# Will this change to a Trainium2 kernel pass its check?

The kernel runs 3 model parts in a row (llama1b, internvit, internlm) on the 8 cores of one Trainium2 chip. It is written with Tile and Bass and kept as a source tree under src/, which a build step joins into one file. The check builds it, runs it in the instruction-level simulator with the race detector on, and compares the outputs with a reference. The source before the change passes.

## The change

~~~diff
--- a/src/common/sections.py
+++ b/src/common/sections.py
@@ -13,7 +13,7 @@
         wide = [*placed, e.banks.tensor[:], *(e.stream.tensors[s][:] for s in sorted(e.stream.touched))]
         for lane in e.lanes:
             if lane.count > before[lane.name]:
-                end = Gate(e.tc, f"{name}_{lane.name}", placed if lane is e.pool else wide)
+                end = Gate(e.tc, f"{name}_{lane.name}", [] if lane is e.pool else wide)
                 lane.wait((lane.sem, lane.count))
                 lane.eng.sem_inc(end.sem, 1)
                 done[end.raise_by(1)] = end.tensors
--- a/src/internvit/attention.py
+++ b/src/internvit/attention.py
@@ -1,15 +1,20 @@
 from src.common.names import AF, AXIS, OP
 def scores(e, u):
-    nc, a, pe, dve = e.nc, e.arena, e.pe, e.dve
+    nc, a, pe = e.nc, e.arena, e.pe
     here = slice(128 * u, 128 * u + 128)
-    top = a.small2[:, 16 + 4 * (u % 2) : 20 + 4 * (u % 2)]
+    e.at["scores2", u] = []
     pe.wait(*(e.at["qkv2", i, u0] for i in (0, 1) for u0 in (0, 2)))
-    dve.wait(e.at.get(("maxT2", u - 2)), e.at.get(("max2", u - 2)))
     for hs, lo, hi in (([0], 0, 512), ([1], 0, 512), ([0, 1], 512, 640)):
         b, w = e.banks.next(pe), hi - lo
         for i, h in enumerate(hs):
             ins = nc.tensor.matmul(out=b.f[:, i * w : (i + 1) * w], lhsT=a.q2T[:, h, here], rhs=a.k2T[:, h, lo:hi], start=True, stop=True)
-        dve.wait(pe.mark(ins))
+        e.at["scores2", u].append((b, pe.mark(ins), hs, lo, w))
+def maxima(e, u):
+    nc, a, dve = e.nc, e.arena, e.dve
+    top = a.small2[:, 16 + 4 * (u % 2) : 20 + 4 * (u % 2)]
+    dve.wait(e.at.get(("maxT2", u - 2)), e.at.get(("max2", u - 2)))
+    for b, m, hs, lo, w in e.at["scores2", u]:
+        dve.wait(m)
         at = (2 if lo else 0) + hs[0]
         b.free = dve.mark(nc.vector.tensor_reduce(out=top[:, at : at + len(hs)], in_=b.f[:, 0 : len(hs) * w].rearrange("p (h n) -> p h n", n=w), axis=AXIS.X, op=OP.max, negate=True))
     dve.wait(b.free, e.at["maxT", 5])
@@ -63,7 +68,7 @@
     for q in range(2):
         b = e.banks.next(pe)
         m = e.at["part2", u, "pe"] = pe.mark(nc.tensor.matmul(out=b.f[:], lhsT=a.mix2T[:, u % 2], rhs=wo[:, 512 * q : 512 * q + 512], start=True, stop=True))
-        lane, copy = e.act, nc.scalar.copy
+        lane, copy = ((e.act, nc.scalar.copy), (e.dve, nc.vector.tensor_copy))[q]
         lane.wait(m)
         b.free = e.at["part2", u, q] = lane.mark(copy(out=a.part2[:, u, 512 * q : 512 * q + 512], in_=b.f[:]))
 def send(e, lo, hi):
--- a/src/internvit/mlp.py
+++ b/src/internvit/mlp.py
@@ -28,7 +28,7 @@
     w = view(e.stream.tensor("w2_down"), [4, 1024])
     pe.wait(e.at["fold", 1], e.at["gelu", min(u, 1), 3])
     part = a.partM[:, (4, 0, 1, 2, 3)[u], :]
-    free = [e.at["r4", "sent"], e.at["r5", "sent"], e.at["values2", 4]]
+    free = [e.at["values2", 4]] if u == 0 else [e.at["r5", "sent"], e.at["r6", "sent"]]
     for q in range(2):
         b = e.banks.next(pe)
         for j in range(4):
--- a/src/llama/attention.py
+++ b/src/llama/attention.py
@@ -1,9 +1,7 @@
 from src.common.names import AF, AXIS, OP
 def scores(e, t):
-    nc, a, pe, dve = e.nc, e.arena, e.pe, e.dve
+    nc, a, pe = e.nc, e.arena, e.pe
     here, n = slice(128 * t, 128 * t + 128), 128 * (t + 1)
-    z = a.z[:, t % 2, :, 64]
-    top = a.small[:, 24 + 8 * (t % 2) : 32 + 8 * (t % 2)]
     pe.wait(e.at["heads", t], e.at["mask"])
     main = min(n, 512)
     per = 512 // main
@@ -11,7 +9,7 @@
     if n > 512:
         tail = n - 512
         groups += [(list(range(h, h + 512 // tail)), 512, n) for h in range(0, 4, 512 // tail)]
-    dve.wait(e.at.get(("maxT", t - 2)))
+    e.at["scores", t] = []
     for hs, lo, hi in groups:
         b, w = e.banks.next(pe), hi - lo
         for i, h in enumerate(hs):
@@ -20,10 +18,18 @@
             ins = nc.tensor.matmul(out=o, lhsT=a.qT[:, h, here], rhs=a.kT[:, lo:hi], start=True, stop=not last)
             if last:
                 ins = nc.tensor.matmul(out=o[:, w - 128 : w], lhsT=a.ident[:], rhs=a.mask[:], start=False, stop=True)
-        dve.wait(pe.mark(ins))
-        dst = z[:, hs[0] : hs[-1] + 1] if n <= 512 else top[:, (4 if lo else 0) + hs[0] : (4 if lo else 0) + hs[-1] + 1]
+        e.at["scores", t].append((b, pe.mark(ins), hs, lo, w))
+def maxima(e, t):
+    nc, a, dve = e.nc, e.arena, e.dve
+    z, top = a.z[:, t % 2, :, 64], a.small[:, 24 + 8 * (t % 2) : 32 + 8 * (t % 2)]
+    wide = t > 3
+    dve.wait(e.at.get(("maxT", t - 2)))
+    for b, m, hs, lo, w in e.at["scores", t]:
+        dve.wait(m)
+        at = (4 if lo else 0) + hs[0]
+        dst = top[:, at : at + len(hs)] if wide else z[:, hs[0] : hs[-1] + 1]
         b.free = dve.mark(nc.vector.tensor_reduce(out=dst, in_=b.f[:, 0 : len(hs) * w].rearrange("p (h n) -> p h n", n=w), axis=AXIS.X, op=OP.max, negate=True))
-    if n > 512:
+    if wide:
         dve.wait(b.free)
         dve.mark(nc.vector.tensor_tensor(out=z, in0=top[:, 0:4], in1=top[:, 4:8], op=OP.min))
     e.at["max", t] = (dve.sem, dve.count)
--- a/src/llama/tail.py
+++ b/src/llama/tail.py
@@ -37,7 +37,7 @@
 def sum_right(e, q):
     nc, a, dve = e.nc, e.arena, e.dve
     cols = slice(512 * (q % 2), 512 * (q % 2) + 512)
-    got = lambda i: e.at[{0: "r0", 1: "r0", 2: "r2", 3: "r2", 4: "r4", 5: "r5", 6: "r5"}[i], "got"]
+    got = lambda i: e.at[{0: "r0", 1: "r0", 2: "r2", 3: "r2", 4: "r4", 5: "r5", 6: "r6"}[i], "got"]
     b = e.banks.next(e.pe)
     pieces = [(0, a.recvR[:, 0, cols], got(0))] if q < 2 else [(t, a.recvR[:, t + 1, cols], got(t + 1)) for t in range(6)]
     dve.wait(rows.gather(e, b, pieces))
--- a/src/schedule.py
+++ b/src/schedule.py
@@ -13,13 +13,13 @@
 from src.internvit import plan as iv_plan
 from src.internvit import tail as iv_tail
 from src.llama import attention, front, middle, mlp, plan, tail
-STEPS = {"F": front.turn, "Q": front.project, "R": front.rotary, "H": front.heads, "S": attention.scores, "M": attention.max_rows,
+STEPS = {"F": front.turn, "Q": front.project, "R": front.rotary, "H": front.heads, "S": attention.scores, "D": attention.maxima, "M": attention.max_rows,
          "T": attention.weights, "V": attention.values, "X": attention.mix_columns, "W": attention.output}
-FIRST = "F0 F1 Q0 R0 F2 Q1 R1 H0 Q2 R2 H1 S0 M0 S1 H2 T0 M1 S2 V0 T1 X0 M2 V1 W0 T2 X1 W1 V2 X2 W2"
-SECOND = "F3 F4 Q3 R3 F5 Q4 R4 H3 Q5 R5 H4 S3 H5 M3 S4 T3 M4 V3 T4 X3 A0 S5 W3 V4 M5 X4 B0 T5 W4 V5 X5 W5"
-IV = {"S": iv_attention.scores, "M": iv_attention.max_rows, "T": iv_attention.weights, "V": iv_attention.values, "X": iv_attention.mix_columns, "W": iv_attention.output,
+FIRST = "F0 Q0 R0 F1 Q1 R1 F2 H0 S0 D0 Q2 R2 H1 M0 S1 D1 T0 H2 S2 V0 X0 M1 T1 D2 W0 V1 X1 M2 T2 W1 V2 X2 F3 W2"
+SECOND = "F4 Q3 R3 F5 Q4 R4 A0 H3 Q5 R5 S3 D3 B0 H4 S4 M3 T3 H5 V3 X3 D4 W3 S5 M4 T4 V4 X4 D5 W4 M5 T5 V5 X5 W5"
+IV = {"S": iv_attention.scores, "D": iv_attention.maxima, "M": iv_attention.max_rows, "T": iv_attention.weights, "V": iv_attention.values, "X": iv_attention.mix_columns, "W": iv_attention.output,
       "R": tail.right, "N": iv_middle.norm, "P": iv_middle.spread}
-ATTEND = "S0 S1 M0 R4 T0 M1 V0 T1 X0 S2 W0 V1 M2 X1 T2 W1 S3 V2 X2 M3 W2 T3 N0 S4 V3 X3 M4 W3 T4 P0 V4 X4 W4 R5"
+ATTEND = "S0 D0 S1 D1 M0 R4 T0 M1 S2 V0 X0 D2 T1 W0 S3 M2 V1 X1 D3 T2 W1 S4 M3 V2 X2 D4 T3 W2 N0 M4 V3 X3 T4 W3 P0 V4 X4 W4 R5 R6"
 def run(tc, ins, outs):
     e = Env(tc, ins, outs)
     nc, a = tc.nc, e.arena
@@ -39,18 +39,19 @@
             if u % 2 == 0:
                 iv_mlp.send(e, u - 1, u + 1)
     store(e, pid, 0, y0)
-    with section(e, "internlm"):
+    with section(e, "internlm_up"):
         lm_mlp.up(e, 0)
         iv_tail.run(e, 1)
         iv_tail.run(e, 2)
         e.exchange.to_rank0("y1", y1, a.y1[0:112, :], [y1, a.y1], [e.at["y1", i] for i in range(3)])
+    store(e, pid, 1, y1)
+    with section(e, "internlm_down"):
         lm_mlp.up(e, 1)
         lm_mlp.down(e, 0)
         lm_mlp.down(e, 1)
         lm_mlp.rows_out(e, 0)
         lm_mlp.rows_out(e, 1)
         e.exchange.to_rank0("y2", y2, a.y2[16:32, :], [y2, a.y2], [e.at["y2", side, q] for side in range(2) for q in range(2)])
-    store(e, pid, 1, y1)
     nc.sync.dma_start(out=outs[2][:, :].rearrange("(c i) n -> c i n", i=16), in_=y2[0:6], cond=pid < 1)
 def llama_attention(e, pid):
     e.stream.want(*plan.loads(e.ins), *iv_plan.loads(e.ins), *lm_plan.loads(e.ins))
@@ -111,8 +112,8 @@
     tail.sum_left(e, 1)
     iv_front.norm(e, 1)
     tail.right(e, 1)
+    iv_front.spread(e, 1)
     tail.send_right(e, 0, 2)
-    iv_front.spread(e, 1)
     tail.right(e, 2)
     tail.right(e, 3)
     tail.send_right(e, 2, 4)
@@ -122,27 +123,23 @@
     iv_front.value_rows(e)
     for step in ATTEND.split():
         IV[step[0]](e, int(step[1]))
-        if step == "R4":
-            tail.send_right(e, 4, 5)
-        if step == "W0":
-            iv_attention.send(e, 0, 1)
-        if step == "W2":
-            iv_attention.send(e, 1, 3)
-        if step == "W4":
-            e.stream.release("w2_qkvo", e.at["part2", 4, "pe"], e.at["qkv2", 1])
-            iv_attention.send(e, 3, 5)
-            e.exchange.credit("part2 free", [a.h3Tb[:]], [e.at[o, "sent"] for o in ("o20", "o21", "o23")])
+        if step in ("R4", "R5", "R6"):
+            i = int(step[1])
+            tail.send_right(e, i, i + 1)
+        if step in ("W0", "W2", "W4"):
+            u = int(step[1])
+            iv_attention.send(e, max(u - 1, 0), u + 1)
+    e.stream.release("w2_qkvo", e.at["part2", 4, "pe"], e.at["qkv2", 1])
+    e.exchange.credit("part2 free", [a.h3Tb[:]], [e.at[o, "sent"] for o in ("o20", "o21", "o23")])
+    e.exchange.credit("hid free", [a.h4T[:], a.recv4[:]], [e.at["down"]])
 def internvit_middle(e, y0):
     a = e.arena
     iv_middle.norm(e, 1)
     iv_mlp.up(e, 0)
     e.nc.scalar.preload_act_table_set("natural_log_exp_and_others")
-    tail.right(e, 6)
+    iv_middle.spread(e, 1)
     for j in range(0, 8, 2):
-        e.stream.release(("w_down", j), e.at["down"])
-    tail.send_right(e, 5, 7)
-    e.exchange.credit("hid free", [a.h4T[:], a.recv4[:]], [e.at["down"]])
-    iv_middle.spread(e, 1)
+        e.stream.release(("w_down", j), e.at["down"], e.at["h31", "got"])
     iv_mlp.down(e, 0)
     iv_mlp.send(e, 0, 1)
     for q in (2, 3, 0, 1):
~~~

## Review

The change moves waits, splits scores from maxima, empties the tensor list of the pool lane's gate at section end, and reorders sends. The change edits src/common/sections.py. Which lanes and semaphores does a Gate tie at a section's end?

~~~text
$ cat -n src/common/sections.py | sed -n '1,60p'
1	from contextlib import contextmanager
2	from src.common.lanes import Gate
3	@contextmanager
4	def section(e, name):
5	    before = {lane.name: lane.count for lane in e.lanes}
6	    e.gates.clear()
7	    e.stream.touched.clear()
8	    e.arena.touched.clear()
9	    done = {}
10	    with e.tc.tile_critical(name=name, done=done):
11	        yield
12	        placed = [t[:] for t in e.arena.touched.values()]
13	        wide = [*placed, e.banks.tensor[:], *(e.stream.tensors[s][:] for s in sorted(e.stream.touched))]
14	        for lane in e.lanes:
15	            if lane.count > before[lane.name]:
16	                end = Gate(e.tc, f"{name}_{lane.name}", placed if lane is e.pool else wide)
17	                lane.wait((lane.sem, lane.count))
18	                lane.eng.sem_inc(end.sem, 1)
19	                done[end.raise_by(1)] = end.tensors
20	        for g in e.gates:
21	            if all(lane.seen.get(g.sem.num, 0) < g.count for lane in e.lanes):
22	                done[g.sem, g.count] = [t[:] for t in g.tensors]
~~~

src/common/sections.py lines 14 to 22 show that each lane used in a section waits for its own count and raises a gate, and the pool gate carried placed tensors, which the change empties. In src/common/lanes.py, how do Gate, wait and mark work?

~~~text
$ cat -n src/common/lanes.py | sed -n '1,80p'
1	class Lane:
2	    def __init__(self, tc, eng, name):
3	        self.eng, self.name, self.sem, self.count, self.seen = eng, name, tc.alloc_semaphore(name), 0, {}
4	    def mark(self, ins):
5	        ins.then_inc(self.sem, 1)
6	        self.count += 1
7	        return self.sem, self.count
8	    def wait(self, *marks):
9	        for m in marks:
10	            if m is not None and self.seen.get(m[0].num, 0) < m[1]:
11	                self.eng.wait_ge(*m)
12	                self.seen[m[0].num] = m[1]
13	class Gate:
14	    def __init__(self, tc, name, tensors):
15	        self.sem, self.count, self.tensors = tc.alloc_semaphore(name), 0, tensors
16	    def raise_by(self, n):
17	        self.count += n
18	        return self.sem, self.count
~~~

src/common/lanes.py lines 1 to 18 show that mark counts on one semaphore per lane, wait skips marks already seen, and a Gate stores its tensors unchecked. Next come the uses of the pool lane and of the gpsimd engine in src. Which accesses run there?

~~~text
$ grep -rnE 'pool|gpsimd' src
src/llama/tail.py:14:    e.pool.wait(e.at["columns", 1])
src/llama/tail.py:15:    e.at["y0 clear"] = e.pool.mark(e.nc.gpsimd.memset(e.arena.y0[32:64, 0:1024], 0.0))
src/llama/tail.py:16:    e.pool.wait(e.at["y0 clear"])
src/llama/front.py:53:    nc, a, pe, dve, pool = e.nc, e.arena, e.pe, e.dve, e.pool
src/llama/front.py:56:    pool.wait(e.at["qk", t], e.at["trig", t], e.at.get(("turned", t - 1)))
src/llama/front.py:57:    nc.gpsimd.tensor_tensor(out=rb[:, :, 0:32], in0=qk[:, :, 32:64], in1=sin.unsqueeze(1).broadcast_to([128, 5, 32]), op=OP.mult)
src/llama/front.py:58:    crossed = pool.mark(nc.gpsimd.tensor_tensor(out=rb[:, :, 32:64], in0=qk[:, :, 0:32], in1=sin.unsqueeze(1).broadcast_to([128, 5, 32]), op=OP.mult))
src/llama/middle.py:9:    e.pool.wait(e.at["pick"], e.at["fills"])
src/llama/middle.py:10:    e.at["x1_zero"] = e.pool.mark(nc.gpsimd.memset(a.x1[32:64, :], 0.0))
src/llama/middle.py:11:    e.pool.wait(e.at["x1_zero"])
src/internvit/front.py:21:    nc, a, pool = e.nc, e.arena, e.pool
src/internvit/front.py:22:    pool.wait(e.at["hTB free"])
src/internvit/front.py:24:        pool.wait(pool.mark(nc.gpsimd.memset(t[lo:128], value)))
src/internvit/front.py:25:    pool.wait(pool.mark(nc.gpsimd.memset(a.k2T[64:65], 1.0)))
src/internvit/front.py:26:    e.at["ones2"] = pool.mark(nc.gpsimd.memset(a.v2[:, :, :, 64:65], 1.0))
src/internvit/front.py:27:    pool.wait(e.at["ones2"])
src/internvit/plan.py:11:    nc, a, pool = e.nc, e.arena, e.pool
src/internvit/plan.py:19:    pool.wait(gate.raise_by(16), e.stream.mark[key])
src/internvit/plan.py:23:    pool.wait(pool.mark(nc.gpsimd.tensor_tensor(out=w, in0=w, in1=a.flat[:].unsqueeze(1).broadcast_to([128, n, 1024]), op=OP.mult)))
src/internvit/plan.py:24:    e.at["fold", i] = pool.mark(nc.gpsimd.tensor_tensor(out=row, in0=row, in1=a.flat[32 * i : 32 * i + 1, :], op=OP.mult))
src/internvit/plan.py:25:    pool.wait(e.at["fold", i])
src/schedule.py:79:    through = [(lane.sem, lane.count) for lane in (e.pe, e.act, e.dve, e.pool)]
src/internlm/mlp.py:28:    e.pool.wait(e.at["down"])
src/internlm/mlp.py:29:    e.at["part4"] = e.pool.mark(e.nc.gpsimd.memset(e.arena.part4[96:128, :], 0.0))
src/internlm/mlp.py:30:    e.pool.wait(e.at["part4"])
src/common/sections.py:16:                end = Gate(e.tc, f"{name}_{lane.name}", placed if lane is e.pool else wide)
src/common/consts.py:39:    nc, a, pool, dve = e.nc, e.arena, e.pool, e.dve
src/common/consts.py:41:    nc.gpsimd.memset(one, 1.0)
src/common/consts.py:42:    pool.wait(pool.mark(nc.gpsimd.memset(low, 0.0)))
src/common/consts.py:43:    nc.gpsimd.affine_select(out=dig, in_=one.rearrange("p (i b) -> p i b", b=8), pattern=[[-1, 16], [-16, 8]], compare_op=OP.is_equal, fill=0.0, base=0, channel_multiplier=1)
src/common/consts.py:44:    pool.wait(pool.mark(nc.gpsimd.affine_select(out=one, in_=one, pattern=[[-1, 128]], compare_op=OP.is_equal, fill=0.0, base=0, channel_multiplier=1)))
src/common/consts.py:45:    e.at["ident"] = pool.mark(nc.gpsimd.tensor_copy(out=a.ident[:], in_=one))
src/common/consts.py:46:    pool.wait(pool.mark(nc.gpsimd.affine_select(out=low, in_=low, pattern=[[-1, 128]], compare_op=OP.is_ge, fill=MASKED, base=0, channel_multiplier=1)))
src/common/consts.py:47:    e.at["mask"] = pool.mark(nc.gpsimd.tensor_copy(out=a.mask[:], in_=low))
src/common/consts.py:48:    nc.gpsimd.memset(a.z[:], 0.0)
src/common/consts.py:49:    nc.gpsimd.memset(a.v[:, :, 64:65], 1.0)
src/common/consts.py:50:    pool.wait(pool.mark(nc.gpsimd.memset(a.eps[:], 1e-6)))
src/common/consts.py:51:    pool.mark(nc.gpsimd.memset(a.qT[64:128], 0.0))
src/common/consts.py:52:    pool.wait(pool.mark(nc.gpsimd.memset(a.kT[64:128], 0.0)))
src/common/consts.py:53:    pool.wait(pool.mark(nc.gpsimd.memset(a.kT[64:65, :], 1.0)))
(53 lines in all)
~~~

The list shows pool work in front, consts, plan, tail and middle, and in lm mlp.clear at lines 28 to 30. The hazards are pool writes unordered at section ends, mainly part4; partM slots reused early; and bank reuse by split scores. Next come the definitions in src/common. In which files do the arena and the banks stand?

~~~text
$ grep -rnE 'def |import .*[Ee]xchange' src/common
src/common/norm.py:2:def inv_sqrt(e, out, x, scale, ready):
src/common/arena.py:81:    def __init__(self, nc):
src/common/arena.py:86:    def __getattr__(self, name):
src/common/sections.py:4:def section(e, name):
src/common/banks.py:3:    def __init__(self, ap):
src/common/banks.py:6:    def __init__(self, nc):
src/common/banks.py:9:    def next(self, lane):
src/common/stream.py:2:    def __init__(self, e, tensors, now):
src/common/stream.py:6:    def want(self, *loads):
src/common/stream.py:9:    def feed(self):
src/common/stream.py:22:    def tensor(self, key):
src/common/stream.py:25:    def release(self, key, *marks):
src/common/stream.py:28:    def join(self, slot, *marks):
src/common/lanes.py:2:    def __init__(self, tc, eng, name):
src/common/lanes.py:4:    def mark(self, ins):
src/common/lanes.py:8:    def wait(self, *marks):
src/common/lanes.py:14:    def __init__(self, tc, name, tensors):
src/common/lanes.py:16:    def raise_by(self, n):
src/common/rows.py:2:def first_row(t):
src/common/rows.py:4:def gather(e, bank, pieces, base=()):
src/common/rows.py:14:def columns(e, src, rows, blocks, ready, evacuate):
src/common/consts.py:8:def gain(e, name):
src/common/consts.py:11:def bias(e, name, rows=slice(0, 128)):
src/common/consts.py:14:def load_gains(e, names, queue):
src/common/consts.py:25:def load_biases(e):
src/common/consts.py:32:def turn_biases(e):
src/common/consts.py:38:def fill(e):
src/common/env.py:3:from src.common.exchange import Exchange
src/common/env.py:7:    def __init__(self, tc, ins, outs):
src/common/env.py:18:    def gate(self, name, tensors):
src/common/exchange.py:5:    def __init__(self, e):
src/common/exchange.py:7:    def send(self, name, out, src, tensors, after, repeat=None, rearrange=None, **sizes):
src/common/exchange.py:17:    def credit(self, name, buffers, after):
src/common/exchange.py:24:    def to_rank0(self, name, out, src, tensors, after):
~~~

The arena stands in src/common/arena.py and the banks in src/common/banks.py. In the arena, what shares bytes with part2 and partM?

~~~text
$ cat -n src/common/arena.py | sed -n '1,80p'
1	from math import prod
2	from src.common.names import BF, F32
3	SLOT, SLOTS = 8192, 12
4	TOP = SLOT * SLOTS
5	PLAN = {
6	    "ident": (TOP, [128, 128], BF),
7	    "mask": (TOP + 256, [128, 128], BF),
8	    "pick": (TOP + 512, [128, 208], BF),
9	    "cols": (TOP + 928, [128, 8], F32),
10	    "gains": (TOP + 960, [128, 80], BF),
11	    "z": (TOP + 1312, [128, 2, 4, 65], BF),
12	    "small": (TOP + 2368, [128, 48], F32),
13	    "eps": (TOP + 2560, [128, 1], F32),
14	    "small2": (TOP + 112832, [128, 64], F32),
15	    "ones": (TOP + 113088, [128, 112], BF),
16	    "x1": (TOP + 2592, [128, 2048], F32),
17	    "own": (TOP + 10784, [128, 2048], BF),
18	    "y0": (TOP + 10784, [128, 2048], BF),
19	    "xn": (TOP + 14880, [128, 2048], BF),
20	    "junk": (TOP + 14880, [128, 2048], BF),
21	    "xn2": (TOP + 14880, [128, 1024], BF),
22	    "brow": (TOP + 16928, [33, 1024], BF),
23	    "hs": (TOP + 18976, [128, 2, 16, 48], BF),
24	    "vecrows": (TOP + 18976, [128, 128], BF),
25	    "hs2a": (TOP + 18976, [128, 8, 32], BF),
26	    "hs2b": (TOP + 19488, [128, 8, 48], BF),
27	    "hs3a": (TOP + 20256, [128, 8, 16], BF),
28	    "hs3b": (TOP + 20512, [128, 8, 64], BF),
29	    "hs4": (TOP + 21536, [128, 16, 16], BF),
30	    "hTA": (TOP + 22048, [128, 8, 768], BF),
31	    "silu": (TOP + 34336, [128, 2, 384], F32),
32	    "pT": (TOP + 37408, [128, 2, 6, 4, 128], BF),
33	    "part": (TOP + 49696, [128, 3, 2048], BF),
34	    "recvA": (TOP + 61984, [128, 3, 2048], BF),
35	    "recvB": (TOP + 74272, [128, 3, 2048], BF),
36	    "xT": (TOP + 86560, [128, 2, 16, 128], BF),
37	    "qT": (TOP + 94752, [128, 4, 768], BF),
38	    "kT": (TOP + 100896, [128, 768], BF),
39	    "v": (TOP + 102432, [128, 6, 65], BF),
40	    "qk": (TOP + 103232, [128, 2, 5, 64], F32),
41	    "rot_a": (TOP + 105792, [128, 5, 64], F32),
42	    "rot_b": (TOP + 107072, [128, 5, 64], F32),
43	    "turned": (TOP + 108352, [128, 2, 5, 64], BF),
44	    "trig": (TOP + 109632, [128, 3, 6, 32], BF),
45	    "mix": (TOP + 110784, [128, 2, 4, 64], BF),
46	    "mixT": (TOP + 111808, [128, 2, 2, 128], BF),
47	    "hTB": (TOP + 37408, [128, 8, 768], BF),
48	    "hid": (TOP + 49696, [128, 8, 768], BF),
49	    "partL": (TOP + 61984, [128, 5, 1024], BF),
50	    "recvL": (TOP + 72224, [128, 5, 1024], BF),
51	    "recvR": (TOP + 22048, [128, 7, 1024], BF),
52	    "flat": (TOP + 91680, [128, 1024], BF),
53	    "h2Ta": (TOP + 36384, [128, 8, 256], BF),
54	    "h2Tb": (TOP + 40480, [128, 8, 384], BF),
55	    "v2": (TOP + 46624, [128, 5, 2, 65], BF),
56	    "v2T": (TOP + 47936, [128, 640], BF),
57	    "mix2": (TOP + 47936, [128, 2, 128], BF),
58	    "mix2T": (TOP + 48448, [128, 2, 128], BF),
59	    "q2T": (TOP + 82464, [128, 2, 640], BF),
60	    "k2T": (TOP + 85024, [128, 2, 640], BF),
61	    "p2T": (TOP + 66080, [128, 2, 10, 128], BF),
62	    "part2": (TOP + 36384, [128, 5, 1024], BF),
63	    "recv2": (TOP + 72224, [128, 5, 1024], BF),
64	    "x1b": (TOP + 87584, [128, 1024], F32),
65	    "h3Ta": (TOP + 93728, [128, 8, 128], BF),
66	    "h3Tb": (TOP + 36384, [128, 8, 512], BF),
67	    "hid2": (TOP + 82464, [128, 4, 640], BF),
68	    "recvM": (TOP + 46624, [128, 1, 1024], BF),
69	    "partM": (TOP + 61984, [128, 5, 1024], BF),
70	    "y1": (TOP + 91680, [128, 1024], BF),
71	    "h4T": (TOP + 49696, [128, 8, 256], BF),
72	    "recv4": (TOP + 53792, [128, 2, 1024], BF),
73	    "part4": (TOP + 57888, [128, 2048], BF),
74	    "hid3T": (TOP + 22048, [128, 8, 96], BF),
75	    "silu3": (TOP + 23584, [128, 2, 384], F32),
76	    "y2": (TOP + 2592, [128, 2048], BF),
77	}
78	LATE = (TOP + 96448, TOP + 104640)
79	END = max(at + (4 if dt is F32 else 2) * prod(shape[1:]) for at, shape, dt in PLAN.values())
80	class Arena:
~~~

Lines 49, 61 and 69 of arena put partL and partM on the same 5 slots of 2048 bytes from TOP + 61984, with p2T from 66080; part2 and h3Tb both begin at 36384. In src/llama/tail.py, which partL slot does each right part use, and which sends free it?

~~~text
$ cat -n src/llama/tail.py | sed -n '1,60p'
1	from src.common import rows
2	from src.common.names import OP
3	from src.llama import mlp
4	PIECE_SLOT = (0, 1, 2, 3, 0, 0, 1)
5	def left(e, t):
6	    a = e.arena
7	    for q in range(2):
8	        e.at["left", t, q] = mlp.down(e, t, q, a.partL[:, t - 1, 512 * q : 512 * q + 512])
9	def send_left(e, half):
10	    a = e.arena
11	    lo, hi = ((0, 2), (2, 5))[half]
12	    e.exchange.send(f"l{half}", a.recvL[:, lo:hi, :], a.partL[:, lo:hi, :], [a.recvL, a.partL], [e.at["left", hi, q] for q in range(2)], rearrange="R (S i) t n -> S (R i) t n", i=16)
13	def clear(e):
14	    e.pool.wait(e.at["columns", 1])
15	    e.at["y0 clear"] = e.pool.mark(e.nc.gpsimd.memset(e.arena.y0[32:64, 0:1024], 0.0))
16	    e.pool.wait(e.at["y0 clear"])
17	def sum_left(e, half):
18	    nc, a, dve = e.nc, e.arena, e.dve
19	    dve.wait(e.at["y0 clear"])
20	    rw = slice(64 * half, 64 * half + 48)
21	    for q in range(2):
22	        cols = slice(512 * q, 512 * q + 512)
23	        b = e.banks.next(e.pe)
24	        dve.wait(rows.gather(e, b, [(t, a.recvL[:, t - 1, cols], e.at[f"l{half}", "got"]) for t in ((1, 2), (3, 4, 5))[half]]))
25	        b.free = e.at["y0", half, q] = dve.mark(nc.vector.tensor_tensor(out=a.y0[rw, cols], in0=b.f[rw, :], in1=a.x1[rw, cols], op=OP.add))
26	def right(e, i):
27	    a = e.arena
28	    t, side, slot = max(i - 1, 0), min(i, 1), PIECE_SLOT[i]
29	    sent = {0: "l0", 1: "l0", 2: "l1", 3: "l1", 4: "r0", 5: "r4", 6: "r0"}[i]
30	    for q in range(2):
31	        e.at["right", i, q] = mlp.down(e, t, 2 * side + q, a.partL[:, slot, 512 * q : 512 * q + 512], [e.at[sent, "sent"]])
32	def send_right(e, lo, hi):
33	    a = e.arena
34	    s = PIECE_SLOT[lo]
35	    after = [e.at["right", hi - 1, q] for q in range(2)] + [e.at["l1", "got"]]
36	    e.exchange.send(f"r{lo}", a.recvR[:, lo:hi, :], a.partL[:, s : s + hi - lo, :], [a.recvR, a.partL], after, rearrange="R (S i) t n -> S (R i) t n", i=16)
37	def sum_right(e, q):
38	    nc, a, dve = e.nc, e.arena, e.dve
39	    cols = slice(512 * (q % 2), 512 * (q % 2) + 512)
40	    got = lambda i: e.at[{0: "r0", 1: "r0", 2: "r2", 3: "r2", 4: "r4", 5: "r5", 6: "r5"}[i], "got"]
41	    b = e.banks.next(e.pe)
42	    pieces = [(0, a.recvR[:, 0, cols], got(0))] if q < 2 else [(t, a.recvR[:, t + 1, cols], got(t + 1)) for t in range(6)]
43	    dve.wait(rows.gather(e, b, pieces))
44	    n = 16 if q < 2 else 112
45	    out = slice(512 * q, 512 * q + 512)
46	    dve.wait(e.at["normed2", 0], e.at["normed2", 1])
47	    b.free = e.at["y0_all"] = dve.mark(nc.vector.tensor_tensor(out=a.y0[0:n, out], in0=b.f[0:n, :], in1=a.x1[0:n, out], op=OP.add))
~~~

PIECE_SLOT at line 4 of tail puts right 5 in slot 0 and right 6 in slot 1, and line 29 makes right 5 await r4 sent and right 6 await r0 sent. In src/internvit/mlp.py, which lanes wait for free in down?

~~~text
$ cat -n src/internvit/mlp.py | sed -n '1,55p'
1	from src.common import consts
2	from src.common.names import AF
3	from src.llama.plan import view
4	def up(e, i):
5	    nc, a, pe, act = e.nc, e.arena, e.pe, e.act
6	    hT, per = (a.h3Tb, 64) if i else (a.h3Ta, 16)
7	    w = view(e.stream.tensor("w2_up"), [8, 512])
8	    pe.wait(e.at[f"h3{i}", "got"], e.stream.mark["w2_up"])
9	    bias = consts.bias(e, "internvit_b_up")
10	    for j in range(4):
11	        if i or j == 0:
12	            b = e.banks.next(pe)
13	        o = b.f[:] if i else b.f[:, 128 * j : 128 * j + 128]
14	        for k in range(8):
15	            ins = nc.tensor.matmul(out=o, lhsT=w[:, k, 128 * j : 128 * j + 128], rhs=hT[:, :, per * k : per * k + per], start=k == 0, stop=k == 7)
16	        m = pe.mark(ins)
17	        if i or j == 3:
18	            act.wait(m)
19	            act.wait(e.at["weights2", 4])
20	            for jj in [j] if i else range(4):
21	                src = b.f[:] if i else b.f[:, 128 * jj : 128 * jj + 128]
22	                dst = a.hid2[:, jj, 128 * i : 128 * i + 8 * per].rearrange("p (u r i) -> p r u i", r=8, i=16)
23	                b.free = e.at["gelu", i, jj] = act.mark(nc.scalar.activation(out=dst, in_=src.rearrange("p (r u i) -> p r u i", r=8, i=16), func=AF.Gelu_apprx_tanh, bias=bias[:, jj : jj + 1]))
24	    if i:
25	        e.stream.release("w2_up", m)
26	def down(e, u):
27	    nc, a, pe = e.nc, e.arena, e.pe
28	    w = view(e.stream.tensor("w2_down"), [4, 1024])
29	    pe.wait(e.at["fold", 1], e.at["gelu", min(u, 1), 3])
30	    part = a.partM[:, (4, 0, 1, 2, 3)[u], :]
31	    free = [e.at["r4", "sent"], e.at["r5", "sent"], e.at["values2", 4]]
32	    for q in range(2):
33	        b = e.banks.next(pe)
34	        for j in range(4):
35	            ins = nc.tensor.matmul(out=b.f[:], lhsT=a.hid2[:, j, 128 * u : 128 * u + 128], rhs=w[:, j, 512 * q : 512 * q + 512], start=j == 0, stop=j == 3)
36	        m = pe.mark(ins)
37	        lane, copy = ((e.act, nc.scalar.copy), (e.dve, nc.vector.tensor_copy))[q]
38	        lane.wait(m, *free)
39	        b.free = e.at["down2", u, q] = lane.mark(copy(out=part[:, 512 * q : 512 * q + 512], in_=b.f[:]))
40	    if u == 4:
41	        e.stream.release("w2_down", m)
42	def send(e, lo, hi):
43	    a = e.arena
44	    s = (4, 0, 1, 2, 3)[lo]
45	    recv, at = (a.recv2, lo) if lo else (a.recvM, 0)
46	    after = [e.at["down2", hi - 1, q] for q in range(2)] + [e.at["h31", "got"] if lo else None]
47	    e.exchange.send(f"m{lo}", recv[:, at : at + hi - lo, :], a.partM[:, s : s + hi - lo, :], [recv, a.partM], after, rearrange="R (S i) t n -> S (R i) t n", i=16)
~~~

In iv down both lanes wait for free, at u 0 in slot 4 and then in slots 0 to 3, which now follow r5 and r6. The split of scores from maxima leaves banks in use with an old free mark meanwhile. In src/common/banks.py, how many banks are there, and what does next wait for?

~~~text
$ cat -n src/common/banks.py | sed -n '1,30p'
1	from src.common.names import BF, F32
2	class Bank:
3	    def __init__(self, ap):
4	        self.f, self.b, self.free = ap, ap.bitcast(BF), None
5	class Banks:
6	    def __init__(self, nc):
7	        self.tensor = nc.alloc_psum_tensor("banks", [128, 8, 512], F32)
8	        self.ring, self.n = [Bank(self.tensor[:, i, :]) for i in range(8)], 0
9	    def next(self, lane):
10	        b = self.ring[self.n % 8]
11	        self.n += 1
12	        lane.wait(b.free)
13	        return b
~~~

There are 8 banks in a fixed ring and next waits only for the free mark set so far, so a bank taken in scores and not yet reduced by maxima is unguarded if the ring comes round. In src/llama/attention.py, how many banks does each step take?

~~~text
$ cat -n src/llama/attention.py | sed -n '1,80p'
1	from src.common.names import AF, AXIS, OP
2	def scores(e, t):
3	    nc, a, pe, dve = e.nc, e.arena, e.pe, e.dve
4	    here, n = slice(128 * t, 128 * t + 128), 128 * (t + 1)
5	    z = a.z[:, t % 2, :, 64]
6	    top = a.small[:, 24 + 8 * (t % 2) : 32 + 8 * (t % 2)]
7	    pe.wait(e.at["heads", t], e.at["mask"])
8	    main = min(n, 512)
9	    per = 512 // main
10	    groups = [(list(range(h, h + per)), 0, main) for h in range(0, 4, per)]
11	    if n > 512:
12	        tail = n - 512
13	        groups += [(list(range(h, h + 512 // tail)), 512, n) for h in range(0, 4, 512 // tail)]
14	    dve.wait(e.at.get(("maxT", t - 2)))
15	    for hs, lo, hi in groups:
16	        b, w = e.banks.next(pe), hi - lo
17	        for i, h in enumerate(hs):
18	            o = b.f[:, i * w : (i + 1) * w]
19	            last = hi == n
20	            ins = nc.tensor.matmul(out=o, lhsT=a.qT[:, h, here], rhs=a.kT[:, lo:hi], start=True, stop=not last)
21	            if last:
22	                ins = nc.tensor.matmul(out=o[:, w - 128 : w], lhsT=a.ident[:], rhs=a.mask[:], start=False, stop=True)
23	        dve.wait(pe.mark(ins))
24	        dst = z[:, hs[0] : hs[-1] + 1] if n <= 512 else top[:, (4 if lo else 0) + hs[0] : (4 if lo else 0) + hs[-1] + 1]
25	        b.free = dve.mark(nc.vector.tensor_reduce(out=dst, in_=b.f[:, 0 : len(hs) * w].rearrange("p (h n) -> p h n", n=w), axis=AXIS.X, op=OP.max, negate=True))
26	    if n > 512:
27	        dve.wait(b.free)
28	        dve.mark(nc.vector.tensor_tensor(out=z, in0=top[:, 0:4], in1=top[:, 4:8], op=OP.min))
29	    e.at["max", t] = (dve.sem, dve.count)
30	def max_rows(e, t):
31	    nc, a, pe, act = e.nc, e.arena, e.pe, e.act
32	    b = e.banks.next(pe)
33	    pe.wait(e.at["max", t])
34	    for h in range(4):
35	        ins = nc.tensor.transpose(out=b.b[0:65, 128 * h : 128 * h + 128], in_=a.z[:, t % 2, h, :], identity=a.ident[:])
36	    e.at["maxT", t] = pe.mark(ins)
37	    act.wait(e.at["maxT", t], e.at["max", t])
38	    b.free = e.at["row", t] = act.mark(nc.scalar.copy(out=a.qT[64:65, :, 128 * t : 128 * t + 128], in_=b.b[64:65, 0:512].rearrange("p (h n) -> p h n", h=4)))
39	def weights(e, t):
40	    nc, a, pe, act = e.nc, e.arena, e.pe, e.act
41	    here = slice(128 * t, 128 * t + 128)
42	    pe.wait(e.at["row", t])
43	    act.wait(e.at.get(("values", t - 2)))
44	    for r in range(t + 1):
45	        b = e.banks.next(pe)
46	        ins = nc.tensor.matmul(out=b.f[:], lhsT=a.kT[:, 128 * r : 128 * r + 128], rhs=a.qT[:, :, here], start=True, stop=r < t)
47	        if r == t:
48	            ins = nc.tensor.matmul(out=b.f[:], lhsT=a.mask[:], rhs=a.ident[:].unsqueeze(1).broadcast_to([128, 4, 128]), start=False, stop=True)
49	        act.wait(pe.mark(ins))
50	        b.free = e.at["exp", t, r] = act.mark(nc.scalar.activation(out=a.pT[:, t % 2, r], in_=b.f[:].rearrange("p (h n) -> p h n", h=4), func=AF.Exp, scale=0.125))
51	def values(e, t):
52	    nc, a, pe, dve = e.nc, e.arena, e.pe, e.dve
53	    b = e.banks.next(pe)
54	    pe.wait(e.at["exp", t, t])
55	    for h in range(4):
56	        for r in range(t + 1):
57	            ins = nc.tensor.matmul(out=b.f[:, 65 * h : 65 * h + 65], lhsT=a.pT[:, t % 2, r, h, :], rhs=a.v[:, r, :], start=r == 0, stop=r == t)
58	    e.at["values", t] = pe.mark(ins)
59	    o = b.f[:, 0:260].rearrange("p (h n) -> p h n", h=4)
60	    inv = a.small[:, 16 + 4 * (t % 2) : 20 + 4 * (t % 2)].unsqueeze(2)
61	    dve.wait(e.at["values", t], e.at.get(("mix", t - 2)))
62	    dve.wait(dve.mark(nc.vector.reciprocal(out=inv, in_=o[:, :, 64:65])), e.at.get(("mixT", t - 2)))
63	    b.free = e.at["mix", t] = dve.mark(nc.vector.tensor_tensor(out=a.mix[:, t % 2], in0=o[:, :, 0:64], in1=inv.broadcast_to([128, 4, 64]), op=OP.mult))
64	def mix_columns(e, t):
65	    nc, a, pe, dve = e.nc, e.arena, e.pe, e.dve
66	    b = e.banks.next(pe)
67	    pe.wait(e.at["mix", t])
68	    for j in range(2):
69	        ins = nc.tensor.transpose(out=b.b[:, 128 * j : 128 * j + 128], in_=a.mix[:, t % 2, 2 * j : 2 * j + 2, :], identity=a.ident[:])
70	    e.at["mixT", t] = pe.mark(ins)
71	    dve.wait(e.at["mixT", t], e.at.get(("part", t - 2, "pe")))
72	    b.free = e.at["mixed", t] = dve.mark(nc.vector.tensor_copy(out=a.mixT[:, t % 2], in_=b.b[:, 0:256].rearrange("p (j n) -> p j n", j=2)))
73	def output(e, t):
74	    nc, a, pe = e.nc, e.arena, e.pe
75	    wo = e.stream.tensor("w_o")[:].rearrange("p (j n) -> p j n", j=2)
76	    part = a.part[:, t % 3, :]
77	    pe.wait(e.at["mixed", t], e.stream.mark["w_o"])
78	    for q in range(4):
79	        b = e.banks.next(pe)
80	        for j in range(2):
~~~

In attention, scores take 4 banks at t 2, values and mix_columns 1 each, max_rows 1, weights t+1: new FIRST runs S2 V0 X0 M1 T1 D2, so 4+1+1+1+2 = 9 of 8, and T1 at r 1 retakes the first S2 bank before D2. For src/internvit/attention.py, how many banks stand between scores and maxima in the new ATTEND, and is part2 still guarded?

~~~text
$ cat -n src/internvit/attention.py | sed -n '1,74p'
1	from src.common.names import AF, AXIS, OP
2	def scores(e, u):
3	    nc, a, pe, dve = e.nc, e.arena, e.pe, e.dve
4	    here = slice(128 * u, 128 * u + 128)
5	    top = a.small2[:, 16 + 4 * (u % 2) : 20 + 4 * (u % 2)]
6	    pe.wait(*(e.at["qkv2", i, u0] for i in (0, 1) for u0 in (0, 2)))
7	    dve.wait(e.at.get(("maxT2", u - 2)), e.at.get(("max2", u - 2)))
8	    for hs, lo, hi in (([0], 0, 512), ([1], 0, 512), ([0, 1], 512, 640)):
9	        b, w = e.banks.next(pe), hi - lo
10	        for i, h in enumerate(hs):
11	            ins = nc.tensor.matmul(out=b.f[:, i * w : (i + 1) * w], lhsT=a.q2T[:, h, here], rhs=a.k2T[:, h, lo:hi], start=True, stop=True)
12	        dve.wait(pe.mark(ins))
13	        at = (2 if lo else 0) + hs[0]
14	        b.free = dve.mark(nc.vector.tensor_reduce(out=top[:, at : at + len(hs)], in_=b.f[:, 0 : len(hs) * w].rearrange("p (h n) -> p h n", n=w), axis=AXIS.X, op=OP.max, negate=True))
15	    dve.wait(b.free, e.at["maxT", 5])
16	    e.at["max2", u] = dve.mark(nc.vector.tensor_tensor(out=a.z[:, u % 2, 0:2, 64], in0=top[:, 0:2], in1=top[:, 2:4], op=OP.min))
17	def max_rows(e, u):
18	    nc, a, pe, act = e.nc, e.arena, e.pe, e.act
19	    b = e.banks.next(pe)
20	    pe.wait(e.at["max2", u])
21	    for h in range(2):
22	        ins = nc.tensor.transpose(out=b.b[0:65, 128 * h : 128 * h + 128], in_=a.z[:, u % 2, h, :], identity=a.ident[:])
23	    e.at["maxT2", u] = pe.mark(ins)
24	    act.wait(e.at["maxT2", u])
25	    b.free = e.at["row2", u] = act.mark(nc.scalar.copy(out=a.q2T[64:65, :, 128 * u : 128 * u + 128], in_=b.b[64:65, 0:256].rearrange("p (h n) -> p h n", h=2)))
26	def weights(e, u):
27	    nc, a, pe, act = e.nc, e.arena, e.pe, e.act
28	    here = slice(128 * u, 128 * u + 128)
29	    pe.wait(e.at["row2", u])
30	    act.wait(e.at.get(("values2", u - 2)), e.at["r2", "sent"])
31	    for b0 in range(0, 10, 4):
32	        b, n = e.banks.next(pe), min(4, 10 - b0)
33	        for i in range(n):
34	            h, r = divmod(b0 + i, 5)
35	            ins = nc.tensor.matmul(out=b.f[:, 128 * i : 128 * i + 128], lhsT=a.k2T[:, h, 128 * r : 128 * r + 128], rhs=a.q2T[:, h, here], start=True, stop=True)
36	        e.at["weights2", u] = pe.mark(ins)
37	        act.wait(e.at["weights2", u])
38	        b.free = e.at["exp2", u] = act.mark(nc.scalar.activation(out=a.p2T[:, u % 2, b0 : b0 + n], in_=b.f[:, 0 : 128 * n].rearrange("p (b n) -> p b n", n=128), func=AF.Exp, scale=0.125))
39	def values(e, u):
40	    nc, a, pe, dve = e.nc, e.arena, e.pe, e.dve
41	    b = e.banks.next(pe)
42	    pe.wait(e.at["exp2", u], e.at["v2"])
43	    for h in range(2):
44	        for r in range(5):
45	            ins = nc.tensor.matmul(out=b.f[:, 65 * h : 65 * h + 65], lhsT=a.p2T[:, u % 2, 5 * h + r, :], rhs=a.v2[:, r, h, :], start=r == 0, stop=r == 4)
46	    e.at["values2", u] = pe.mark(ins)
47	    o = b.f[:, 0:130].rearrange("p (h n) -> p h n", h=2)
48	    inv = a.small2[:, 24 + 2 * (u % 2) : 26 + 2 * (u % 2)].unsqueeze(2)
49	    dve.wait(e.at["values2", u], e.at.get(("mix2", u - 2)))
50	    dve.wait(dve.mark(nc.vector.reciprocal(out=inv, in_=o[:, :, 64:65])), e.at.get(("mixT2", u - 2)), e.at["v2T"])
51	    b.free = e.at["mix2", u] = dve.mark(nc.vector.tensor_tensor(out=a.mix2[:, u % 2].rearrange("p (h n) -> p h n", h=2), in0=o[:, :, 0:64], in1=inv.broadcast_to([128, 2, 64]), op=OP.mult))
52	def mix_columns(e, u):
53	    nc, a, pe, dve = e.nc, e.arena, e.pe, e.dve
54	    b = e.banks.next(pe)
55	    pe.wait(e.at["mix2", u])
56	    e.at["mixT2", u] = pe.mark(nc.tensor.transpose(out=b.b[:, 0:128], in_=a.mix2[:, u % 2], identity=a.ident[:]))
57	    dve.wait(e.at["mixT2", u], e.at.get(("part2", u - 2, "pe")))
58	    b.free = e.at["mixed2", u] = dve.mark(nc.vector.tensor_copy(out=a.mix2T[:, u % 2], in_=b.b[:, 0:128]))
59	def output(e, u):
60	    nc, a, pe = e.nc, e.arena, e.pe
61	    wo = e.stream.tensor("w2_qkvo")[:, 3072:4096]
62	    pe.wait(e.at["mixed2", u], e.at["fold", 0])
63	    for q in range(2):
64	        b = e.banks.next(pe)
65	        m = e.at["part2", u, "pe"] = pe.mark(nc.tensor.matmul(out=b.f[:], lhsT=a.mix2T[:, u % 2], rhs=wo[:, 512 * q : 512 * q + 512], start=True, stop=True))
66	        lane, copy = e.act, nc.scalar.copy
67	        lane.wait(m)
68	        b.free = e.at["part2", u, q] = lane.mark(copy(out=a.part2[:, u, 512 * q : 512 * q + 512], in_=b.f[:]))
69	def send(e, lo, hi):
70	    a = e.arena
71	    after = [e.at["part2", hi - 1, q] for q in range(2)] + [e.at["h21", "got"]]
72	    e.exchange.send(f"o2{lo}", a.recv2[:, lo:hi, :], a.part2[:, lo:hi, :], [a.recv2, a.part2], after, rearrange="R (S i) t n -> S (R i) t n", i=16)
~~~

In internvit attention, scores take 3 banks and S3 M2 V1 X1 D3 gives 3+1+1+1 = 6 of 8; S2 and S4 also fit, and part2 on DVE waits for the matmul mark. In src/internlm/mlp.py, does the empty pool gate leave part4 without a wait?

~~~text
$ cat -n src/internlm/mlp.py | sed -n '1,60p'
1	from src.common import rows
2	from src.common.names import AF, OP
3	from src.llama.plan import view
4	def up(e, half):
5	    nc, a, pe, act, dve = e.nc, e.arena, e.pe, e.act, e.dve
6	    pe.wait(e.at["h4", "got"])
7	    banks = []
8	    for c in ("gate", "up"):
9	        b = e.banks.next(pe)
10	        for j in range(4):
11	            for k in range(16):
12	                key = ("w3", c, k // 4)
13	                if j == 0:
14	                    pe.wait(e.stream.mark[key])
15	                w = view(e.stream.tensor(key), [4, 1024])[:, k % 4, 512 * half + 128 * j : 512 * half + 128 * j + 128]
16	                ins = nc.tensor.matmul(out=b.f[:, 96 * j : 96 * j + 96], lhsT=w, rhs=a.h4T[:, 0:6, 16 * k : 16 * k + 16], start=k == 0, stop=k == 15)
17	        banks.append((b, pe.mark(ins)))
18	    if half:
19	        for c in ("gate", "up"):
20	            for s in range(4):
21	                e.stream.release(("w3", c, s), banks[1][1])
22	    (bg, mg), (bu, mu) = banks
23	    act.wait(mg)
24	    bg.free = act.mark(nc.scalar.activation(out=a.silu3[:, half], in_=bg.f[:, 0:384], func=AF.Silu))
25	    dve.wait(mu, bg.free)
26	    bu.free = e.at["hid3", half] = dve.mark(nc.vector.tensor_tensor(out=a.hid3T[:, 4 * half : 4 * half + 4, :], in0=bu.f[:, 0:384].rearrange("p (j n) -> p j n", j=4), in1=a.silu3[:, half].rearrange("p (j n) -> p j n", j=4), op=OP.mult))
27	def clear(e):
28	    e.pool.wait(e.at["down"])
29	    e.at["part4"] = e.pool.mark(e.nc.gpsimd.memset(e.arena.part4[96:128, :], 0.0))
30	    e.pool.wait(e.at["part4"])
31	def down(e, side):
32	    nc, a, pe = e.nc, e.arena, e.pe
33	    pe.wait(e.at["hid3", 0], e.at["hid3", 1])
34	    marks = []
35	    for q in (2 * side, 2 * side + 1):
36	        b = e.banks.next(pe)
37	        for j in range(8):
38	            key = ("w3", "down", j // 2)
39	            pe.wait(e.stream.mark[key])
40	            w = view(e.stream.tensor(key), [2, 2048])[:, j % 2, 512 * q : 512 * q + 512]
41	            ins = nc.tensor.matmul(out=b.f[0:96, :], lhsT=a.hid3T[:, j, :], rhs=w, start=j == 0, stop=j == 7)
42	        m = pe.mark(ins)
43	        lane, copy = ((e.act, nc.scalar.copy), (e.dve, nc.vector.tensor_copy))[q % 2]
44	        lane.wait(m, e.at["part4"])
45	        b.free = lane.mark(copy(out=a.part4[0:96, 512 * q : 512 * q + 512], in_=b.f[0:96, :]))
46	        marks.append(b.free)
47	    cols = slice(1024 * side, 1024 * side + 1024)
48	    e.exchange.send(f"d4{side}", a.recv4[:, side, :], a.part4[:, cols], [a.recv4, a.part4], marks, rearrange="R (S i) n -> S (R i) n", i=16)
49	def rows_out(e, side):
50	    nc, a = e.nc, e.arena
51	    for q in range(2):
52	        cols = slice(512 * q, 512 * q + 512)
53	        b = e.banks.next(e.pe)
54	        m = rows.gather(e, b, [(1, a.recv4[:, side, cols], e.at[f"d4{side}", "got"])], [(a.ident[0:32, 0:32], a.y1[0:32, cols])])
55	        lane, copy = ((e.act, nc.scalar.copy), (e.dve, nc.vector.tensor_copy))[q]
56	        lane.wait(m, e.at["y0_all"])
57	        b.free = e.at["y2", side, q] = lane.mark(copy(out=a.y2[0:32, 1024 * side + 512 * q : 1024 * side + 512 * q + 512], in_=b.f[0:32, :]))
~~~

In internlm/mlp, line 44 makes both lanes await part4. Waits for y0 clear and fold 1 were read; the consumers of ones2 and x1_zero were not, so that part stays open.

## Verdict

1. The change splits scores from maxima, reorders steps, empties the pool gate, splits r5 into r5 and r6, moves credits and releases, and splits the section internlm.
2. Banks, llama, the heaviest risk: src/common/banks.py has 8 banks in a ring, and next awaits the free mark set so far. Before, scores set b.free right away (attention lines 16 to 25). Now maxima sets it later. New FIRST runs S2 V0 X0 M1 T1 D2: 4+1+1+1+2 = 9 banks. T1 at r 1 retakes the first S2 bank with an old free mark. PE awaits row 1, which follows D1, not D2; DVE in D2 awaits the S2 mark. The T1 matmul and the D2 reduction are unordered on one bank. S4 M3 T3 (5+1+4 = 10) overruns too.
3. Banks, internvit: S3 M2 V1 X1 D3 takes 3+1+1+1 = 6, so it fits.
4. partM: u 0 uses slot 4 after values2 4; later parts await r5 and r6. PIECE_SLOT puts right 5 and right 6 in slots 0 and 1, after r4 sent and r0 sent. The partM hazard is closed.
5. Pool gate: part4 is awaited at internlm/mlp line 44; ones2 and x1_zero consumers were not read, open but lighter.
6. Result: a data race between PE and DVE on a bank.

Forecast: data race.

## The check

~~~text
tile_stack_llama1b_internvit_internlm.py: 30 modules, 1276 lines
E   concourse.bass_interp.WorkerRaceCondition: Worker process crashed during simulation: 1 (exit code 1), 2 (exit code 1), 3 (exit code 1), 4 (exit code 1), 5 (exit code 1), 6 (exit code 1), 7 (exit code 1), 8 (exit code 1)
E   Worker 1 raised bass_rust.PsumBankConflict: PSUM bank conflict (core 0): PE WRITE(banks) and the earlier DVE READ(banks) both use PSUM bank 1, partitions 0-31, and nothing orders them: the earlier instruction is DVE instruction #30 and engine PE is only synchronized with DVE instructions through #28. Two engines may not access one 2048-byte PSUM bank within the same 32-partition quadrant at the same time, reads included and whether or not their bytes overlap (here partitions 0-127 on DVE and 0-127 on PE): the bank is one single-ported RAM per partition and the hardware does not arbitrate. On trn2 the NEFF runs to completion and NRT reports TRAINIUM_NC_ERROR_TYPE_PSUM_COLLISION (NRT_EXEC_COMPLETED_WITH_ERR, code 1004), a colliding read can return corrupted data and a colliding Activation or DVE write is mostly dropped; measured for every pairing of a PE write, an Activation read or write and a DVE read or write in one block, clean across quadrants and across banks. Order the two with a semaphore wait, or put them on different banks. (neuron-cc's scheduler fences such pairs, in a p
E   Prior Instruction I-596 : DVE TensorReduce out=[dt.bfloat16@timed_kernel/z_113_set+64:[[520, 128], [65, 1]]] in=[dt.float32@banks_set+512:[[4096, 128], [384, 1], [1, 384]]] op=AluOpType.max axis=AxisListType.X negate=True  update:S[dve]++1 layer=timed_kernel
E   Current Instruction I-592 :  PE Matmult out=[dt.float32@banks_set+512:[[4096, 128], [1, 512]]] in=[dt.bfloat16@timed_kernel/qT_139_set+128:[[3072, 128], [768, 4], [1, 128]], dt.bfloat16@timed_kernel/kT_140_set+128:[[768, 128], [1, 128]]] start_tensor_calc=True stop_tensor_calc=False tile_size=(128, 128) tile_position=(0, 0)  layer=timed_kernel
E   Prior READ AP: PhysicalAccessPattern(ap=[[4096, 128], [384, 1], [1, 384]], offset=512, dtype=dt.float32, dynamic_ap_info=None, memref='banks', memsetref='banks_set', shape_register=None, bass_ap=None)
E   Current WRITE AP: PhysicalAccessPattern(ap=[[4096, 128], [1, 512]], offset=512, dtype=dt.float32, dynamic_ap_info=None, memref='banks', memsetref='banks_set', shape_register=None, bass_ap=None)
E   Prior Instruction Traceback:
E     File "test_sim_stack_llama1b_internvit_internlm.py", line 1161, in test_tile_stack_llama1b_internvit_internlm
E       _rtest()
E     File "test_sim_stack_llama1b_internvit_internlm.py", line 867, in test_tile_stack_llama1b_internvit_internlm
E       _ret = tile_stack_llama1b_internvit_internlm_kernel(tc, ins, outs)
E     File "src/main.py:6, in tile_stack_llama1b_internvit_internlm_kernel
E       schedule__run(tc, ins, outs)
E     File "src/schedule.py:29, in schedule__run
E       schedule__llama_attention(e, pid)
E     File "src/schedule.py:65, in schedule__llama_attention
E       schedule__STEPS[step[0]](e, int(step[1]))
E     File "src/llama/attention.py:31, in llama_attention__maxima
E       b.free = dve.mark(nc.vector.tensor_reduce(out=dst, in_=b.f[:, 0 : len(hs) * w].rearrange("p (h n) -> p h n", n=w), axis=common_names__AXIS.X, op=common_names__OP.max, negate=True))
E   Current Instruction Traceback:
E     File "test_sim_stack_llama1b_internvit_internlm.py", line 1161, in test_tile_stack_llama1b_internvit_internlm
E       _rtest()
E     File "test_sim_stack_llama1b_internvit_internlm.py", line 867, in test_tile_stack_llama1b_internvit_internlm
E       _ret = tile_stack_llama1b_internvit_internlm_kernel(tc, ins, outs)
E     File "src/main.py:6, in tile_stack_llama1b_internvit_internlm_kernel
E       schedule__run(tc, ins, outs)
E     File "src/schedule.py:29, in schedule__run
E       schedule__llama_attention(e, pid)
E     File "src/schedule.py:65, in schedule__llama_attention
E       schedule__STEPS[step[0]](e, int(step[1]))
E     File "src/llama/attention.py:52, in llama_attention__weights
E       ins = nc.tensor.matmul(out=b.f[:], lhsT=a.kT[:, 128 * r : 128 * r + 128], rhs=a.qT[:, :, here], start=True, stop=r < t)
E   (The other workers' errors are in this exception's `raised`, and on stderr.)
1 failed
~~~

## Finding the cause

The run answered that the T1 matmul with stop unset at r 1 and the D2 reduction of width 384 meet on bank 1. Of the marks of the pool lane, ones2 and x1_zero were left open; the list below shows where these two, fold, y0 clear and part4 are waited for. Do consumers name them?

~~~text
$ grep -rnE '"ones2"|"x1_zero"|"fold"|"y0 clear"|"part4"\]' src
src/llama/tail.py:15:    e.at["y0 clear"] = e.pool.mark(e.nc.gpsimd.memset(e.arena.y0[32:64, 0:1024], 0.0))
src/llama/tail.py:16:    e.pool.wait(e.at["y0 clear"])
src/llama/tail.py:19:    dve.wait(e.at["y0 clear"])
src/llama/middle.py:10:    e.at["x1_zero"] = e.pool.mark(nc.gpsimd.memset(a.x1[32:64, :], 0.0))
src/llama/middle.py:11:    e.pool.wait(e.at["x1_zero"])
src/llama/middle.py:22:    dve.wait(e.at["own"], e.at["pick"], e.at["x1_zero"])
src/internvit/tail.py:7:    pe.wait(e.at["fold", 1])
src/internvit/mlp.py:29:    pe.wait(e.at["fold", 1], e.at["gelu", min(u, 1), 3])
src/internvit/front.py:26:    e.at["ones2"] = pool.mark(nc.gpsimd.memset(a.v2[:, :, :, 64:65], 1.0))
src/internvit/front.py:27:    pool.wait(e.at["ones2"])
src/internvit/front.py:48:    lane.wait(done, e.at["ones2"])
src/internvit/plan.py:24:    e.at["fold", i] = pool.mark(nc.gpsimd.tensor_tensor(out=row, in0=row, in1=a.flat[32 * i : 32 * i + 1, :], op=OP.mult))
src/internvit/plan.py:25:    pool.wait(e.at["fold", i])
src/internvit/attention.py:67:    pe.wait(e.at["mixed2", u], e.at["fold", 0])
src/internvit/middle.py:10:    e.pe.wait(e.at["fold", 0])
src/schedule.py:96:            iv_plan.fold(e, 1, [e.at["fold", 0]])
src/internlm/mlp.py:29:    e.at["part4"] = e.pool.mark(e.nc.gpsimd.memset(e.arena.part4[96:128, :], 0.0))
src/internlm/mlp.py:30:    e.pool.wait(e.at["part4"])
src/internlm/mlp.py:44:        lane.wait(m, e.at["part4"])
src/internlm/front.py:9:    act.wait(e.at["y1", 0], free, e.at["fold", 1])
~~~

Each of the marks ones2, x1_zero, fold, y0 clear and part4 is named in a wait of a lane other than pool; the list does not show whether every consumer follows such a wait. The cause of the report is the place of D2 after T1 in the new order. The question is whether moving three maxima ahead of weights gives a passing kernel.

PsumBankConflict names a DVE TensorReduce of width 384 (maxima 2) and a PE matmul of weights on bank 1 with stop unset, which is weights 1 at r 1. In src/common/banks.py, next awaits only the free mark set so far, and maxima now sets it. From S2 the new FIRST takes 4 (scores) + 1 (V0) + 1 (X0) + 1 (M1) + 2 (T1) = 9 of 8 banks before D2, so T1 at r 1 retakes the first S2 bank on its old mark. SECOND repeats it: S4 5 + M3 1 + T3 4 = 10 by the end of T3, ahead of D4, and S5 6 + M4 1 + T4 5 = 12 by the end of T4, ahead of D5. The change's FIRST line set off the report; its SECOND line holds the same pattern. With D2, D4 and D5 ahead of T1, T3 and T4, 7, 6 and 7 banks are out.

~~~diff
--- a/src/schedule.py
+++ b/src/schedule.py
@@ -15,8 +15,8 @@
 from src.llama import attention, front, middle, mlp, plan, tail
 STEPS = {"F": front.turn, "Q": front.project, "R": front.rotary, "H": front.heads, "S": attention.scores, "D": attention.maxima, "M": attention.max_rows,
          "T": attention.weights, "V": attention.values, "X": attention.mix_columns, "W": attention.output}
-FIRST = "F0 Q0 R0 F1 Q1 R1 F2 H0 S0 D0 Q2 R2 H1 M0 S1 D1 T0 H2 S2 V0 X0 M1 T1 D2 W0 V1 X1 M2 T2 W1 V2 X2 F3 W2"
-SECOND = "F4 Q3 R3 F5 Q4 R4 A0 H3 Q5 R5 S3 D3 B0 H4 S4 M3 T3 H5 V3 X3 D4 W3 S5 M4 T4 V4 X4 D5 W4 M5 T5 V5 X5 W5"
+FIRST = "F0 Q0 R0 F1 Q1 R1 F2 H0 S0 D0 Q2 R2 H1 M0 S1 D1 T0 H2 S2 V0 X0 M1 D2 T1 W0 V1 X1 M2 T2 W1 V2 X2 F3 W2"
+SECOND = "F4 Q3 R3 F5 Q4 R4 A0 H3 Q5 R5 S3 D3 B0 H4 S4 M3 D4 T3 H5 V3 X3 W3 S5 M4 D5 T4 V4 X4 W4 M5 T5 V5 X5 W5"
 IV = {"S": iv_attention.scores, "D": iv_attention.maxima, "M": iv_attention.max_rows, "T": iv_attention.weights, "V": iv_attention.values, "X": iv_attention.mix_columns, "W": iv_attention.output,
       "R": tail.right, "N": iv_middle.norm, "P": iv_middle.spread}
 ATTEND = "S0 D0 S1 D1 M0 R4 T0 M1 S2 V0 X0 D2 T1 W0 S3 M2 V1 X1 D3 T2 W1 S4 M3 V2 X2 D4 T3 W2 N0 M4 V3 X3 T4 W3 P0 V4 X4 W4 R5 R6"
~~~

The bank conflict should be gone, since each maxima now sets the free marks before the ring returns to a bank of its scores. The kernel likely passes on all 8 cores; a wait lost elsewhere in the change, such as on the stream or at the section split, is the remaining risk.

~~~text
tile_stack_llama1b_internvit_internlm.py: 30 modules, 1276 lines
Relative error of output 0 in the simulator: 4.035e-03
Relative error of output 1 in the simulator: 5.367e-03
Relative error of output 2 in the simulator: 6.607e-03
1 passed
~~~

## Why

In the changed src/llama/attention.py, scores takes banks from the ring of 8 in src/common/banks.py, but maxima sets their free marks, while next waits for the mark set so far. In the new FIRST, S2 V0 X0 M1 T1 take 9 banks (4+1+1+1+2) before D2, so weights 1 at r 1 writes the first S2 bank with no wait for its reduction. The run bears this out: PsumBankConflict names a PE Matmult and a DVE TensorReduce of width 384 on bank 1. With D2, D4 and D5 ahead of T1, T3 and T4, the check passed; the runs do not isolate D4 and D5. In the source before and the version that passed, each scores bank got its new free mark in the program before next handed it out again; in the failing order, the first S2 bank did not.

Read before the verdict: src/common/sections.py:1-60, src/common/lanes.py:1-80, src/common/arena.py:1-80, src/llama/tail.py:1-60, src/internvit/mlp.py:1-55, src/common/banks.py:1-30, src/llama/attention.py:1-80, src/internvit/attention.py:1-74, src/internlm/mlp.py:1-60.
